# Will this change to a Trainium2 kernel pass its check?

The kernel runs 3 model parts in a row (starcoder3, gmlpb, pe) on the 8 cores of one Trainium2 chip. It is written with Tile and Bass and kept as a source tree under src/, which a build step joins into one file. The check builds it, runs it in the instruction-level simulator with the race detector on, and compares the outputs with a reference. The source before the change passes.

## The change

~~~diff
--- a/src/star/first.py
+++ b/src/star/first.py
@@ -87,10 +87,10 @@
     s.dve.wait(s.m["tables_raw"])
     for i, t in enumerate((s.ga, s.ba)):
         s.m["gab"] = s.dve.mark(s.dve.e.tensor_copy(s.gab[:, i], t))
-def gain(s, p, helper):
+def gain(s, p, turns):
     s.m["h", p] = []
     for k in range(24):
-        e = helper if k % 4 == 3 else s.pool
+        e = turns[k % len(turns)]
         e.wait(s.m["gab"], *(s.m["raw", p, k // 8, c] for c in range((EARLY, TILES - EARLY)[p])))
         h, g, b = s.hT[p][:, k], s.gab[:, 0, k : k + 1], s.gab[:, 1, k : k + 1]
         ins = e.e.activation(h, h, ACT.Identity, bias=b, scale=g) if e is s.act else e.e.tensor_scalar(h, h, g, b, ALU.mult, ALU.add)
--- a/src/star/order.py
+++ b/src/star/order.py
@@ -29,32 +29,33 @@
     first.copy(s, 1, (D, D, D))
     first.squares_on_act(s, 2)
     qkv.own_weights(s)
-    first.gain(s, 0, A)
+    first.gain(s, 0, (s.pool, s.pool, s.pool, A))
     accs = [B(j).take(s.pe) for j in range(4)]
     first.stats_from_sums(s, 2)
     first.normalise(s, 2)
     first.stats(s, 3)
     for k in range(24):
         qkv.chunk(s, 0, k, accs)
+        if k == 2:
+            s.m["tables"] = rope.tables(s, s.raw_tables, s.m["tables_raw"], 5, 64, True, s.wide, s.turn_ring, (s.cos, s.sin))
         if k == 6:
             first.turn(s, 2, s.turn_ring)
             first.copy(s, 2, (A, A, A))
             first.normalise(s, 3)
             first.stats(s, 4)
-        if k == 18:
+            first.normalise(s, 4)
+        if k == 14:
             first.turn(s, 3, s.turn_ring)
             first.copy(s, 3, (A, A, A))
-            vectors.turn(s, s.turn_ring)
+    first.turn(s, 4, s.turn_ring)
+    first.copy(s, 4, (A, D, A))
+    vectors.turn(s, s.turn_ring)
+    s.m["rows_gone"] = [(s.dve, s.dve.n), (s.pe, s.pe.n)]
+    qkv.send_kv(s, 0, *accs[3], B(3))
     out.load(s, s.pid["sp"])
     up.load(s)
-    qkv.send_kv(s, 0, *accs[3], B(3))
-    first.normalise(s, 4)
-    first.turn(s, 4, s.turn_ring)
-    first.copy(s, 4, (A, D, A))
-    s.m["rows_gone"] = [(s.dve, s.dve.n), (s.pe, s.pe.n)]
-    first.gain(s, 1, D)
+    first.gain(s, 1, (D, s.pool, A, D, s.pool, D, A, D))
     qkv.scale_bias(s)
-    s.m["tables"] = rope.tables(s, s.raw_tables, s.m["tables_raw"], 5, 64, True, s.wide, s.turn_ring, (s.cos, s.sin))
     s.preload(ACT.Exp)
     for j in range(3):
         qkv.evacuate(s, 0, j, *accs[j], B(j))
~~~

## Review

The change reorders src/star/order.py and widens gain in src/star/first.py. What does the whole order in src/star/order.py look like before the change, and what stands on each side of the moved lines?

~~~text
$ cat -n src/star/order.py | sed -n '1,80p'
1	from src.common import consts, fold, rope, vectors
2	from src.common.clock import Count
3	from src.common.kit import ACT
4	from src.gmlp import plan as gplan
5	from src.pe import plan as eplan
6	from src.star import attend, down, first, norm2, out, qkv, up
7	from src.star.config import N
8	def front(s):
9	    B = s.banks.ring
10	    s.m["eps"] = s.dve.mark(s.dve.e.memset(s.eps, 1e-5))
11	    first.load_first(s)
12	    _small_loads(s)
13	    s.preload(ACT.Sqrt)
14	    vectors.load(s)
15	    consts.build(s)
16	    fold.build(s)
17	    s.turn_ring = B(5, 6, 7)
18	    first.stats(s, 0)
19	    first.sum_on_act(s, 2)
20	    first.normalise(s, 0)
21	    first.stats(s, 1)
22	    wide, A, D = B(4, 5, 6, 7, 0, 1, 2, 3), s.act, s.dve
23	    first.turn(s, 0, wide)
24	    first.copy(s, 0, (A, A, A))
25	    first.load_rest(s)
26	    first.widen_gain(s)
27	    first.normalise(s, 1)
28	    first.turn(s, 1, wide)
29	    first.copy(s, 1, (D, D, D))
30	    first.squares_on_act(s, 2)
31	    qkv.own_weights(s)
32	    first.gain(s, 0, A)
33	    accs = [B(j).take(s.pe) for j in range(4)]
34	    first.stats_from_sums(s, 2)
35	    first.normalise(s, 2)
36	    first.stats(s, 3)
37	    for k in range(24):
38	        qkv.chunk(s, 0, k, accs)
39	        if k == 6:
40	            first.turn(s, 2, s.turn_ring)
41	            first.copy(s, 2, (A, A, A))
42	            first.normalise(s, 3)
43	            first.stats(s, 4)
44	        if k == 18:
45	            first.turn(s, 3, s.turn_ring)
46	            first.copy(s, 3, (A, A, A))
47	            vectors.turn(s, s.turn_ring)
48	    out.load(s, s.pid["sp"])
49	    up.load(s)
50	    qkv.send_kv(s, 0, *accs[3], B(3))
51	    first.normalise(s, 4)
52	    first.turn(s, 4, s.turn_ring)
53	    first.copy(s, 4, (A, D, A))
54	    s.m["rows_gone"] = [(s.dve, s.dve.n), (s.pe, s.pe.n)]
55	    first.gain(s, 1, D)
56	    qkv.scale_bias(s)
57	    s.m["tables"] = rope.tables(s, s.raw_tables, s.m["tables_raw"], 5, 64, True, s.wide, s.turn_ring, (s.cos, s.sin))
58	    s.preload(ACT.Exp)
59	    for j in range(3):
60	        qkv.evacuate(s, 0, j, *accs[j], B(j))
61	        qkv.rotate(s, 0, j, s.turn_ring)
62	    accs = B(0, 1)
63	    s.score_ring, s.flip_ring, s.mix_ring = B(2, 3, 4), B(5, 6), B(7)
64	    qkv.send_kv(s, 1, *next(qkv.block(s, 1, None, accs)), accs)
65	    units = _units(s)
66	    for j in range(3):
67	        for third, part in enumerate(qkv.block(s, 1, j, accs)):
68	            if third == 0 and j < 2:
69	                qkv.receive_kv(s, j)
70	                qkv.rotate(s, j, None, s.flip_ring)
71	                qkv.turn_v(s, ((0, 1), (2, 3, 4))[j], s.flip_ring)
72	            if (j, third) != (0, 0):
73	                next(units)
74	        qkv.evacuate(s, 1, j, *part, accs)
75	        qkv.rotate(s, 1, j, s.flip_ring)
76	    s.attention = units
77	def _small_loads(s):
78	    raw = Count(s.tc, "tables_raw")
79	    for t, n in ((s.ga, "g_a"), (s.ba, "b_a")):
80	        raw.add(s.act.e.dma_start(out=t, in_=s.ins[N + n].rearrange("(p k) -> p k", p=128)), 16)
~~~

The order is printed: the change moves rope.tables into the chunk loop at k == 2, normalise 4 to k == 6, and out.load and up.load behind send_kv. What do the functions in src/star/first.py read, write, wait on and mark?

~~~text
$ cat -n src/star/first.py | sed -n '1,80p'
1	from src.common.banks import half
2	from src.common.clock import Ring
3	from src.common.kit import BF, F32, ALU, ACT
4	from src.common.plan import region
5	from src.star.config import N, TILES, D, EARLY
6	def place(s):
7	    f, b, d = region(s, "F"), region(s, "B"), region(s, "D")
8	    s.x = Ring([f.take(f"xin{i}", [128, D]) for i in range(4)])
9	    s.wq = b.take("wq", [128, 24, 384])
10	    s.wk, s.wv = s.early.take("wk", [128, 24, 32]), s.early.take("wv", [128, 24, 32])
11	    s.hT = (d.take("hTa", [128, 24, 256]), d.take("hTb", [128, 24, 384]))
12	    s.ln_junk = region(s, "D", 24576).take("ln_junk", [128, D])
13	    s.gab = s.early.take("gab", [128, 2, 24], F32)
14	    s.ln_small = s.early.take("ln_small", [128, TILES, 44], F32)
15	def load_first(s):
16	    s.m["x"], s.m["wq"] = {}, []
17	    for t in range(3):
18	        _load_x(s, t)
19	    by_partition = lambda n: s.ins[N + n].rearrange("(p k) n -> p k n", p=128)
20	    s.m["wkv"] = [s.stream.load(t, by_partition(n)) for t, n in ((s.wk, "w_k"), (s.wv, "w_v"))]
21	    _load_wq(s, 0)
22	def load_rest(s):
23	    _load_x(s, 3)
24	    _load_wq(s, 1)
25	    _load_x(s, 4)
26	    _load_wq(s, 2)
27	    _load_wq(s, 3)
28	def _load_wq(s, g):
29	    k = slice(6 * g, 6 * g + 6)
30	    s.m["wq"] += [s.stream.load(s.wq[:, k], s.ins[N + "w_q"].rearrange("(p k) n -> p k n", p=128)[:, k])] * 6
31	def _load_x(s, t):
32	    i, slot, free = s.x.open()
33	    cuts = (0, D // 2, D) if t == 0 else (0, D)
34	    src = s.ins[N + "x"][t * 128 : (t + 1) * 128, :]
35	    s.m["x"][t] = (i, slot, [s.stream.load(slot[:, a:b], src[:, a:b], free) for a, b in zip(cuts, cuts[1:])])
36	def stats(s, t):
37	    dve, act, (_, x, loaded), sm = s.dve, s.act, s.m["x"][t], s.ln_small[:, t]
38	    for k in range(6):
39	        dve.wait(loaded[-1] if k > 2 else loaded[0])
40	        last = dve.e.bn_stats(sm[:, 6 * k : 6 * k + 6], x[:, k * 512 : (k + 1) * 512])
41	    dve.wait(dve.mark(last))
42	    mv = dve.mark(dve.e.bn_aggr(sm[:, 36:38], sm[:, 0:36].rearrange("p (a b) -> p a b", b=6)))
43	    act.wait(mv, s.m["eps"])
44	    s.m["ln_sd", t] = act.mark(act.e.activation(sm[:, 38:39], sm[:, 37:38], ACT.Sqrt, bias=s.eps, scale=1.0))
45	def sum_on_act(s, t):
46	    act, (_, x, loaded), sm = s.act, s.m["x"][t], s.ln_small[:, t]
47	    act.wait(*loaded)
48	    s.m["ln_sum"] = act.mark(act.e.activation(s.ln_junk, x, ACT.Copy, accum_out=sm[:, 40:41]))
49	def squares_on_act(s, t):
50	    act, (_, x, _), sm = s.act, s.m["x"][t], s.ln_small[:, t]
51	    act.wait(s.m["ln_sum"])
52	    s.m["ln_sums"] = act.mark(act.e.activation(s.ln_junk, x, ACT.Square, accum_out=sm[:, 41:42]))
53	def stats_from_sums(s, t):
54	    dve, act, sm = s.dve, s.act, s.ln_small[:, t]
55	    dve.wait(s.m["ln_sums"])
56	    dve.wait(dve.mark(dve.e.tensor_scalar(sm[:, 36:38], sm[:, 40:42], 1.0 / D, None, ALU.mult)))
57	    minus_var = dve.mark(dve.e.scalar_tensor_tensor(sm[:, 42:43], sm[:, 36:37], sm[:, 36:37], sm[:, 37:38], ALU.mult, ALU.subtract))
58	    act.wait(minus_var)
59	    s.m["ln_sd", t] = act.mark(act.e.activation(sm[:, 38:39], sm[:, 42:43], ACT.Sqrt, bias=s.eps, scale=-1.0))
60	def normalise(s, t):
61	    dve, (i, x, _), sm = s.dve, s.m["x"][t], s.ln_small[:, t]
62	    dve.wait(s.m["ln_sd", t])
63	    dve.wait(dve.mark(dve.e.reciprocal(sm[:, 39:40], sm[:, 38:39])))
64	    for piece in range(3):
65	        c = x[:, piece * 1024 : (piece + 1) * 1024]
66	        s.m["xn", t] = dve.mark(dve.e.tensor_scalar(c, c, sm[:, 36:37], sm[:, 39:40], ALU.subtract, ALU.mult))
67	def turn(s, t, ring):
68	    i, x, _ = s.m["x"][t]
69	    x, s.m["turned", t] = x.rearrange("p (q k) -> p k q", k=24), []
70	    for piece in range(3):
71	        b, ps = ring.take(s.pe)
72	        s.pe.wait(s.m["xn", t], s.m["ident"])
73	        for k in range(8):
74	            last = s.pe.e.transpose(half(ps)[:, k * 128 : (k + 1) * 128], x[:, piece * 8 + k], s.c["ident"])
75	        s.m["turned", t].append((ring, b, ps, s.pe.mark(last)))
76	    s.x.give(i, s.m["turned", t][-1][3])
77	def copy(s, t, clocks):
78	    p, c = (0, t) if t < EARLY else (1, t - EARLY)
79	    for piece, (ring, b, ps, done) in enumerate(s.m["turned", t]):
80	        clock = clocks[piece]
~~~

rope.tables is one of the moved calls, with s.wide and s.turn_ring among its arguments. Which tiles does src/common/rope.py read and write, on which engines and after which waits?

~~~text
$ cat -n src/common/rope.py | sed -n '1,80p'
1	from src.common.banks import half
2	from src.common.kit import ALU
3	def tables(s, raws, loaded, tiles, width, twice, wides, ring, outs):
4	    dve, pe, act, marks = s.dve, s.pe, s.act, []
5	    dve.wait(loaded)
6	    for raw, w in zip(raws, wides):
7	        if twice:
8	            parts = [w[:, :, h * width : (h + 1) * width] for h in range(2)]
9	        else:
10	            v = w.rearrange("p t (h c two) -> p t h c two", h=2, two=2)
11	            parts = [v[:, :, h, :, e] for h in range(2) for e in range(2)]
12	        for part in parts:
13	            mark = dve.mark(dve.e.tensor_copy(part, raw))
14	        marks.append(mark)
15	    for w, out, mark in zip(wides, outs, list(marks)):
16	        b, ps = ring.take(pe)
17	        pe.wait(mark, s.m["ident"])
18	        for t in range(tiles):
19	            last = pe.e.transpose(half(ps)[:, t * 128 : (t + 1) * 128], w[:, t], s.c["ident"])
20	        act.wait(pe.mark(last))
21	        src = half(ps)[:, : tiles * 128].rearrange("f (t p) -> f t p", t=tiles)
22	        marks.append(act.mark(act.e.copy(out.rearrange("f (p t) -> f t p", t=tiles), src)))
23	        ring.give(b, marks[-1])
24	    return marks
25	def apply(s, rot, rot_ready, q, ready, cos, sin, tables, out, ring, temps):
26	    dve, pe, n = s.dve, s.pe, q.shape[1]
27	    b, ps = ring.take(pe)
28	    pe.wait(ready, rot_ready)
29	    turned = pe.mark(pe.e.matmul(ps[:, :n], lhsT=rot, rhs=q, start=True, stop=True))
30	    i, a = temps[0].take(dve)
31	    dve.wait(ready, *tables)
32	    m1 = dve.mark(dve.e.tensor_tensor(a[:, :n], q, cos, ALU.mult))
33	    j, c = temps[1].take(dve)
34	    dve.wait(turned)
35	    m2 = dve.mark(dve.e.tensor_tensor(c[:, :n], ps[:, :n], sin, ALU.mult))
36	    ring.give(b, m2)
37	    dve.wait(m1, m2)
38	    done = dve.mark(dve.e.tensor_tensor(out, a[:, :n], c[:, :n], ALU.add))
39	    temps[0].give(i, done)
40	    temps[1].give(j, done)
41	    return done
~~~

In tables, dve waits for the loaded raws and writes the wides, pe waits for the bank's credit, the dve mark and ident, and act waits for pe and copies to the outs; no wait guards against earlier users of the bytes of wides or outs. Hazards: overlap of those tiles, ring bank order, engine-order cycles, gab marks and rows_gone. How do copy and gain in src/star/first.py end?

~~~text
$ cat -n src/star/first.py | sed -n '77,125p'
77	def copy(s, t, clocks):
78	    p, c = (0, t) if t < EARLY else (1, t - EARLY)
79	    for piece, (ring, b, ps, done) in enumerate(s.m["turned", t]):
80	        clock = clocks[piece]
81	        clock.wait(done, s.m["ln_sums"] if p else None)
82	        out = s.hT[p][:, piece * 8 : piece * 8 + 8, c * 128 : (c + 1) * 128]
83	        src = half(ps).rearrange("p (k t) -> p k t", k=8)
84	        s.m["raw", p, piece, c] = clock.mark(clock.e.copy(out, src) if clock is s.act else clock.e.tensor_copy(out, src))
85	        ring.give(b, s.m["raw", p, piece, c])
86	def widen_gain(s):
87	    s.dve.wait(s.m["tables_raw"])
88	    for i, t in enumerate((s.ga, s.ba)):
89	        s.m["gab"] = s.dve.mark(s.dve.e.tensor_copy(s.gab[:, i], t))
90	def gain(s, p, helper):
91	    s.m["h", p] = []
92	    for k in range(24):
93	        e = helper if k % 4 == 3 else s.pool
94	        e.wait(s.m["gab"], *(s.m["raw", p, k // 8, c] for c in range((EARLY, TILES - EARLY)[p])))
95	        h, g, b = s.hT[p][:, k], s.gab[:, 0, k : k + 1], s.gab[:, 1, k : k + 1]
96	        ins = e.e.activation(h, h, ACT.Identity, bias=b, scale=g) if e is s.act else e.e.tensor_scalar(h, h, g, b, ALU.mult, ALU.add)
97	        s.m["h", p].append(e.mark(ins))
~~~

Lines 77 to 97 show copy waiting on the transposes, and gain waiting on gab and raw marks before marking each k on its own engine. Which lines of src/ use s.wide, s.cos, s.sin, raw_tables, rows_gone, tables or the h marks?

~~~text
$ grep -rnE 's\.wide|"wide|"cos|"sin|s\.cos|s\.sin|raw_tables|rows_gone|"tables|m\["h"|early' src
src/pe/plan.py:41:def load_early(s, after):
src/pe/plan.py:43:    s.m["etab"] = [st.load(r, ins[N + n].rearrange("(p t) w -> p t w", p=128), after) for n, r in zip(("cos", "sin"), s.eraw)]
src/schedule.py:33:    s.cos, s.sin = g.take("cos", [128, 640]), g.take("sin", [128, 640])
src/schedule.py:34:    s.sink = g.take("sink", [128, 1], F32)
src/schedule.py:38:    early = s.early = region(s, "B", 28 * 1024)
src/schedule.py:39:    s.wide = [early.take(f"wide{i}", [128, 5, 128]) for i in range(2)]
src/schedule.py:40:    s.raw_tables = [early.take(n + "_raw", [128, 5, 64]) for n in ("cos", "sin")]
src/star/first.py:10:    s.wk, s.wv = s.early.take("wk", [128, 24, 32]), s.early.take("wv", [128, 24, 32])
src/star/first.py:13:    s.gab = s.early.take("gab", [128, 2, 24], F32)
src/star/first.py:14:    s.ln_small = s.early.take("ln_small", [128, TILES, 44], F32)
src/star/first.py:87:    s.dve.wait(s.m["tables_raw"])
src/star/first.py:91:    s.m["h", p] = []
src/star/first.py:97:        s.m["h", p].append(e.mark(ins))
src/star/order.py:54:    s.m["rows_gone"] = [(s.dve, s.dve.n), (s.pe, s.pe.n)]
src/star/order.py:57:    s.m["tables"] = rope.tables(s, s.raw_tables, s.m["tables_raw"], 5, 64, True, s.wide, s.turn_ring, (s.cos, s.sin))
src/star/order.py:78:    raw = Count(s.tc, "tables_raw")
src/star/order.py:81:    for t, n in zip(s.raw_tables, ("cos", "sin")):
src/star/order.py:82:        s.m["tables_raw"] = raw.add(s.act.e.dma_start(out=t, in_=s.ins[N + n].rearrange("(p t) w -> p t w", p=128)), 16)
src/star/order.py:136:    eplan.load_early(s, up_over)
src/star/attend.py:33:            e.wait(s.m["rows_gone"])
src/star/qkv.py:31:    pe.wait(s.m["h", p][k], s.m["wkv_own"], s.m["wq"][k])
src/star/qkv.py:45:        pe.wait(s.m["h", p][k])
src/star/qkv.py:83:    turned = rope.apply(s, s.c["rot_half"], s.m["rot_half"], q[:, :n], mark, s.cos[:, t0 : t0 + n], s.sin[:, t0 : t0 + n], s.m["tables"], out, ring, [s.rope_a, s.rope_b])
~~~

The grep shows s.wide and raw_tables in the early part of region B at 28 * 1024, and rows_gone waited in src/star/attend.py line 33; the bytes are not settled yet. What does src/star/qkv.py place, wait on and issue, especially send_kv and chunk?

~~~text
$ cat -n src/star/qkv.py | sed -n '1,80p'
1	from src.common import rope
2	from src.common.banks import half
3	from src.common.clock import Ring
4	from src.common.kit import F32, ALU, ACT
5	from src.common.plan import region
6	from src.common.vectors import col
7	from src.star.config import N, SCALE, T, PASSES, EARLY
8	def place(s):
9	    g = s.g
10	    s.q, s.k, s.vT, s.v = (g.take(n, sh) for n, sh in (("q", [128, 3, T]), ("k", [128, T]), ("vT", [128, T]), ("v", [128, 5, 128])))
11	    at = g.at_ - g.first
12	    s.rope_s = Ring([g.take(f"rope_s{i}", [128, 384]) for i in range(4)])
13	    s.rope_a, s.rope_b = (Ring([g.take(f"rope_{n}{i}", [128, 384]) for i in range(2)]) for n in "ab")
14	    s.x2s = region(s, "G", at).take("x2s", [80, 8, 384])
15	    c = region(s, "B", 18432)
16	    s.wkv_own = c.take("wkv_own", [128, 24, 64])
17	    s.kv_own = [c.take(f"kv_own{p}", [128, n // 2]) for p, (_, n) in enumerate(PASSES)]
18	    s.kv_all = [c.take(f"kv_all{p}", [128, 2, 2, n // 2]) for p, (_, n) in enumerate(PASSES)]
19	def own_weights(s):
20	    s.dve.wait(*s.m["wkv"])
21	    for i, w in enumerate((s.wk, s.wv)):
22	        s.m["wkv_own"] = s.dve.mark(s.dve.e.tensor_copy(s.wkv_own[:, :, 32 * i : 32 * i + 32], w))
23	def _kv(s, p, k, ps):
24	    n = PASSES[p][1] // 2
25	    w = s.wkv_own[:, k]
26	    for h in range(2):
27	        last = s.pe.e.matmul(ps[64 * h : 64 * h + 64, :n], lhsT=w, rhs=s.hT[p][:, k, h * n : (h + 1) * n], start=k == 0, stop=k == 23)
28	    return last
29	def chunk(s, p, k, accs):
30	    pe = s.pe
31	    pe.wait(s.m["h", p][k], s.m["wkv_own"], s.m["wq"][k])
32	    n = PASSES[p][1]
33	    last = _kv(s, p, k, accs[3][1])
34	    if k == 23:
35	        s.m["kv", p] = pe.mark(last)
36	    for j in range(3):
37	        last = pe.e.matmul(accs[j][1][:, :n], lhsT=s.wq[:, k, j * 128 : (j + 1) * 128], rhs=s.hT[p][:, k], start=k == 0, stop=k == 23)
38	        if k == 23:
39	            s.m["acc", p, j] = pe.mark(last)
40	def block(s, p, j, ring):
41	    pe = s.pe
42	    n = PASSES[p][1]
43	    i, ps = ring.take(pe)
44	    for k in range(24):
45	        pe.wait(s.m["h", p][k])
46	        if j is None:
47	            last = _kv(s, p, k, ps)
48	        else:
49	            last = pe.e.matmul(ps[:, :n], lhsT=s.wq[:, k, j * 128 : (j + 1) * 128], rhs=s.hT[p][:, k], start=k == 0, stop=k == 23)
50	        if j is not None and k % 8 == 7 and k < 23:
51	            yield
52	    s.m[("kv", p) if j is None else ("acc", p, j)] = pe.mark(last)
53	    yield i, ps
54	def send_kv(s, p, i, ps, ring):
55	    n = PASSES[p][1] // 2
56	    s.dve.wait(s.m["kv", p])
57	    mark = s.dve.mark(s.dve.e.tensor_copy(s.kv_own[p], ps[:, :n]))
58	    ring.give(i, mark)
59	    def parts_of(rank):
60	        to = slice(32 * (rank % 4), 32 * (rank % 4) + 32)
61	        return [(s.kv_all[p][to, v, h], s.kv_own[p][64 * h + 32 * v : 64 * h + 32 * v + 32, :]) for v in range(2) for h in range(2)]
62	    s.m["kv_all", p] = s.exchange.to_group(f"kv{p}", parts_of, [mark])
63	    s.m["kv_read", p] = s.exchange.read
64	def receive_kv(s, p):
65	    act, (t0, n) = s.act, PASSES[p]
66	    act.wait(s.m["kv_all", p], s.m["vec"])
67	    whole = s.kv_all[p].rearrange("p v h t -> p v (h t)")
68	    slot, k = s.rope_s.take(act)
69	    mark = act.mark(act.e.activation(k[:, :n], whole[:, 0], ACT.Identity, bias=col(s, N + "b_k"), scale=1.0))
70	    s.m["raw_qk", p, None] = (slot, k, mark)
71	    s.m["vT", p] = act.mark(act.e.activation(s.vT[:, t0 : t0 + n], whole[:, 1], ACT.Identity, bias=col(s, N + "b_v"), scale=1.0))
72	def evacuate(s, p, j, i, ps, ring):
73	    n, act = PASSES[p][1], s.act
74	    act.wait(s.m["acc", p, j], s.m["vec"])
75	    slot, q = s.rope_s.take(act)
76	    mark = act.mark(act.e.activation(q[:, :n], ps[:, :n], ACT.Identity, bias=s.bq_scaled[:, j : j + 1], scale=SCALE))
77	    ring.give(i, mark)
78	    s.m["raw_qk", p, j] = (slot, q, mark)
79	def rotate(s, p, j, ring):
80	    slot, q, mark = s.m["raw_qk", p, j]
~~~

Lines 15 to 18 of src/star/qkv.py put wkv_own, kv_own and kv_all from 18432 in region B; chunk reads hT and wq under the h, wkv_own and wq marks. The neighbours of wide and hT inside src/star/ are still open. Which tiles do the files in src/star/ place, and in which regions?

~~~text
$ grep -rnE 'region\(s|\.take\(f?"|\.take\(n' src/star
src/star/down.py:8:    s.wd = region(s, "B").take("wd", [128, 6, D])
src/star/down.py:9:    e = region(s, "E")
src/star/down.py:10:    one = e.take("part1", [128, TILES, 1024])
src/star/down.py:11:    s.bd80 = region(s, "E").take("bd80", [80, D])
src/star/down.py:12:    s.part = [region(s, "E", 10240).take("part0", [128, TILES, 512]), one, e.take("part2", [128, TILES, 1536])]
src/star/down.py:13:    s.got = [region(s, "G", s.xown_byte).take("got0", [128, TILES, 512])]
src/star/down.py:14:    d = region(s, "D")
src/star/down.py:15:    s.got += [d.take(f"got{j}", [128, TILES, 512]) for j in range(1, 6)]
src/star/down.py:16:    s.y0 = region(s, "C").take("y0", [80, D])
src/star/first.py:7:    f, b, d = region(s, "F"), region(s, "B"), region(s, "D")
src/star/first.py:8:    s.x = Ring([f.take(f"xin{i}", [128, D]) for i in range(4)])
src/star/first.py:9:    s.wq = b.take("wq", [128, 24, 384])
src/star/first.py:10:    s.wk, s.wv = s.early.take("wk", [128, 24, 32]), s.early.take("wv", [128, 24, 32])
src/star/first.py:11:    s.hT = (d.take("hTa", [128, 24, 256]), d.take("hTb", [128, 24, 384]))
src/star/first.py:12:    s.ln_junk = region(s, "D", 24576).take("ln_junk", [128, D])
src/star/first.py:13:    s.gab = s.early.take("gab", [128, 2, 24], F32)
src/star/first.py:14:    s.ln_small = s.early.take("ln_small", [128, TILES, 44], F32)
src/star/norm2.py:9:    t = region(s, "G", 2304, 2304 + 2560)
src/star/norm2.py:10:    s.norm_st = t.take("norm_st", [128, TILES, 2], F32)
src/star/norm2.py:11:    s.norm_got = [t.take(f"norm_got{i}", [128, 8, 2], F32) for i in range(TILES)]
src/star/norm2.py:12:    s.norm_c = [t.take(f"norm_c{i}", [128, 7], F32) for i in range(TILES)]
src/star/norm2.py:13:    s.hn = Ring([t.take(f"hn{i}", [128, 384]) for i in range(2)])
src/star/norm2.py:14:    s.hown = [s.g.take(f"hown{i}", [128, 3, 128]) for i in range(TILES)]
src/star/norm2.py:15:    s.h2 = region(s, "D").take("h2", [128, TILES, 8, 3, 128])
src/star/up.py:6:    s.wu = region(s, "A").take("wu", [128, 24, 768])
src/star/up.py:7:    q = region(s, "G", s.q_byte)
src/star/up.py:8:    s.hid = q.take("hid", [128, 6, T])
src/star/attend.py:7:    f = region(s, "F")
src/star/attend.py:9:    s.pT = Ring([f.take(f"pT{i}", [128, 4, 3, 128]) for i in range(2)])
src/star/attend.py:10:    s.mix = [f.take(f"mix{t}", [128, 3, 128]) for t in range(TILES)]
src/star/attend.py:11:    e = region(s, "E")
src/star/attend.py:12:    s.mixall = [e.take(f"mixall{t}", [128, 8, 3, 128]) for t in range(TILES)]
src/star/qkv.py:10:    s.q, s.k, s.vT, s.v = (g.take(n, sh) for n, sh in (("q", [128, 3, T]), ("k", [128, T]), ("vT", [128, T]), ("v", [128, 5, 128])))
src/star/qkv.py:12:    s.rope_s = Ring([g.take(f"rope_s{i}", [128, 384]) for i in range(4)])
src/star/qkv.py:13:    s.rope_a, s.rope_b = (Ring([g.take(f"rope_{n}{i}", [128, 384]) for i in range(2)]) for n in "ab")
src/star/qkv.py:14:    s.x2s = region(s, "G", at).take("x2s", [80, 8, 384])
src/star/qkv.py:15:    c = region(s, "B", 18432)
src/star/qkv.py:16:    s.wkv_own = c.take("wkv_own", [128, 24, 64])
src/star/qkv.py:17:    s.kv_own = [c.take(f"kv_own{p}", [128, n // 2]) for p, (_, n) in enumerate(PASSES)]
src/star/qkv.py:18:    s.kv_all = [c.take(f"kv_all{p}", [128, 2, 2, n // 2]) for p, (_, n) in enumerate(PASSES)]
(47 lines in all)
~~~

Lines 9 to 14 of src/star/first.py put hTa and hTb in D and ln_junk at 24576 of D, inside hTb. What does src/common/banks.py hold in take and give?

~~~text
$ grep -rnE . src/common/banks.py
1:from src.common.kit import BF
2:class Banks:
3:    def __init__(self, arena):
4:        self.ap = [b[:, :] for b in arena.banks]
5:        self.credit = [[] for _ in self.ap]
6:    def ring(self, *ids):
7:        return BankRing(self, ids)
8:class BankRing:
9:    def __init__(self, banks, ids):
10:        self.banks, self.ids, self.n = banks, ids, 0
11:    def take(self, clock):
12:        i = self.ids[self.n % len(self.ids)]
13:        self.n += 1
14:        marks, self.banks.credit[i] = self.banks.credit[i], None
15:        assert marks is not None, "the bank's last reader comes later in the program"
16:        clock.wait(*marks)
17:        return i, self.banks.ap[i]
18:    def give(self, i, *marks):
19:        self.banks.credit[i] = [*(self.banks.credit[i] or []), *marks]
20:def half(bank):
21:    return bank.bitcast(BF)
~~~

Take asserts a bank was given back and waits on its credit; turn_ring 5, 6, 7 takes and gives in program order in the changed order too. How do waits and marks work in src/common/clock.py, so that the mixed engines in gain and the own-engine waits can be judged?

~~~text
$ cat -n src/common/clock.py | sed -n '1,80p'
1	class Count:
2	    def __init__(self, tc, name):
3	        self.name, self.sem, self.n = name, tc.alloc_semaphore(name), 0
4	    def add(self, ins, by=1):
5	        ins.then_inc(self.sem, by)
6	        return self.expect(by)
7	    def expect(self, by):
8	        self.n += by
9	        return (self, self.n)
10	class Clock(Count):
11	    def __init__(self, tc, engine, name):
12	        super().__init__(tc, name)
13	        self.e, self.seen = engine, {}
14	    def wait(self, *marks):
15	        for mark in marks:
16	            if mark is None:
17	                continue
18	            if isinstance(mark, list):
19	                self.wait(*mark)
20	                continue
21	            count, n = mark
22	            if self.seen.get(count.name, 0) < n:
23	                self.e.wait_ge(count.sem, n)
24	                self.seen[count.name] = n
25	    def mark(self, ins):
26	        return self.add(ins)
27	class Ring:
28	    def __init__(self, slots):
29	        self.slots, self.credit, self.n = slots, [[] for _ in slots], 0
30	    def take(self, clock):
31	        i, slot, marks = self.open()
32	        clock.wait(*marks)
33	        return i, slot
34	    def open(self):
35	        i = self.n % len(self.slots)
36	        self.n += 1
37	        marks, self.credit[i] = self.credit[i], None
38	        assert marks is not None, "the slot's last readers come later in the program"
39	        return i, self.slots[i], marks
40	    def give(self, i, *marks):
41	        self.credit[i] = [*(self.credit[i] or []), *marks]
~~~

Clock.wait skips a wait already seen on the same engine, and marks count by one per engine, so gain 1 on mixed engines gives marks of three counters. Region B is refilled by wd and D by h2, over gab, wide and hT: what orders the later write of wd over gab in src/star/order.py after line 76?

~~~text
$ cat -n src/star/order.py | sed -n '77,140p'
77	def _small_loads(s):
78	    raw = Count(s.tc, "tables_raw")
79	    for t, n in ((s.ga, "g_a"), (s.ba, "b_a")):
80	        raw.add(s.act.e.dma_start(out=t, in_=s.ins[N + n].rearrange("(p k) -> p k", p=128)), 16)
81	    for t, n in zip(s.raw_tables, ("cos", "sin")):
82	        s.m["tables_raw"] = raw.add(s.act.e.dma_start(out=t, in_=s.ins[N + n].rearrange("(p t) w -> p t w", p=128)), 16)
83	def _units(s):
84	    for u in range(18):
85	        if u < 15:
86	            attend.scores(s, u, s.score_ring)
87	            attend.start(s, u, s.score_ring)
88	        if u >= 3 and u % 3 == 2:
89	            attend.product(s, (u - 5) // 3, s.mix_ring)
90	            attend.send(s, (u - 5) // 3)
91	        if 1 <= u < 16:
92	            attend.finish(s, u - 1)
93	        if 2 <= u < 17:
94	            attend.turn(s, u - 2, s.flip_ring)
95	        yield
96	def back(s):
97	    B = s.banks.ring
98	    wo = B(0, 1)
99	    for t in range(5):
100	        for third, _ in enumerate(out.tile(s, t, wo)):
101	            next(s.attention, None)
102	            if t in (2, 3) and third == 0:
103	                norm2.turn(s, t - 2, s.flip_ring)
104	        norm2.send_stats(s, t)
105	        if t:
106	            norm2.normalise(s, t - 1)
107	    s.preload(ACT.Gelu_apprx_tanh)
108	    s.m["mixall_read"] = [(s.pe, s.pe.n)]
109	    attention_over = [(s.pe, s.pe.n), (s.dve, s.dve.n), (s.act, s.act.n), (s.pool, s.pool.n), *s.m["mix_read"]]
110	    ring = B(2, 3, 4)
111	    norm2.turn(s, 2, s.flip_ring)
112	    up.block(s, 0, 0, ring)
113	    norm2.turn(s, 3, s.flip_ring)
114	    norm2.normalise(s, 4)
115	    up.block(s, 0, 1, ring)
116	    up.block(s, 0, 2, ring)
117	    norm2.turn(s, 4, s.flip_ring)
118	    down.send_residual(s)
119	    for m in range(3, 6):
120	        up.block(s, 0, m, ring)
121	    down.load(s, [s.m["h2", 4], *s.m["mixall_read"], *(s.m["acc", 1, j] for j in range(3)), s.m["vT", 1], s.m["kv_read", 1]])
122	    gplan.load_first(s, attention_over)
123	    down.add_bias(s)
124	    s.down_ring = B(5, 6, 7, 0)
125	    for m in range(6):
126	        up.block(s, 1, m, ring)
127	        if m == 4:
128	            for t in range(2):
129	                down.partial(s, 0, t, s.down_ring, (s.dve, s.act)[t % 2])
130	            down.send(s, 0, 0, 2)
131	    up_over = [(s.pe, s.pe.n), (s.act, s.act.n)]
132	    for t in (2, 3):
133	        down.partial(s, 0, t, s.down_ring, (s.dve, s.act)[t % 2])
134	    down.send(s, 0, 2, 2)
135	    gplan.load_second(s, up_over, s.m["got", 0])
136	    eplan.load_early(s, up_over)
137	    s.bulk = iter([(0, 4)] + [(j, t) for j in range(1, 6) for t in range(5)])
138	    fill(s, 1)
139	    down.send(s, 0, 4, 1)
140	    fill(s, 2)
~~~

Down.load waits on the acc 1 marks, whose pe blocks wait on each h mark, so the gab reads stay ordered before wd. Evacuate reads bq_scaled with waits on acc and vec; where does scale_bias write it, on which engine and with which mark, now that tables no longer stands between?

~~~text
$ cat -n src/star/qkv.py | sed -n '72,125p'
72	def evacuate(s, p, j, i, ps, ring):
73	    n, act = PASSES[p][1], s.act
74	    act.wait(s.m["acc", p, j], s.m["vec"])
75	    slot, q = s.rope_s.take(act)
76	    mark = act.mark(act.e.activation(q[:, :n], ps[:, :n], ACT.Identity, bias=s.bq_scaled[:, j : j + 1], scale=SCALE))
77	    ring.give(i, mark)
78	    s.m["raw_qk", p, j] = (slot, q, mark)
79	def rotate(s, p, j, ring):
80	    slot, q, mark = s.m["raw_qk", p, j]
81	    t0, n = PASSES[p]
82	    out = s.k[:, t0 : t0 + n] if j is None else s.q[:, j, t0 : t0 + n]
83	    turned = rope.apply(s, s.c["rot_half"], s.m["rot_half"], q[:, :n], mark, s.cos[:, t0 : t0 + n], s.sin[:, t0 : t0 + n], s.m["tables"], out, ring, [s.rope_a, s.rope_b])
84	    s.rope_s.give(slot, turned)
85	    s.m["qk", p, j] = turned
86	def scale_bias(s):
87	    s.dve.wait(s.m["vec"])
88	    s.m["vec"] = s.dve.mark(s.dve.e.tensor_scalar(s.bq_scaled, s.vec_cols[:, s.vec_at[N + "b_q"] :][:, :3], SCALE, None, ALU.mult))
89	def turn_v(s, tiles, ring):
90	    p = 0 if tiles[0] < EARLY else 1
91	    i, ps = ring.take(s.pe)
92	    s.pe.wait(s.m["vT", p])
93	    for c, t in enumerate(tiles):
94	        last = s.pe.e.transpose(half(ps)[:, c * 128 : (c + 1) * 128], s.vT[:, t * 128 : (t + 1) * 128], s.c["ident"])
95	    done = s.pe.mark(last)
96	    s.dve.wait(done)
97	    n = len(tiles)
98	    mark = s.dve.mark(s.dve.e.tensor_copy(s.v[:, tiles[0] : tiles[0] + n], half(ps)[:, : n * 128].rearrange("p (t f) -> p t f", t=n)))
99	    ring.give(i, mark)
100	    for t in tiles:
101	        s.m["v", t] = mark
~~~

Scale_bias overwrites the vec mark with its own dve mark, so evacuate waits for bq_scaled without the old path through tables. Attention writes pT and mix over xin in F; does each writer in src/star/attend.py wait for rows_gone, or did some rely on tables having waited on dve?

~~~text
$ cat -n src/star/attend.py | sed -n '1,80p'
1	from src.common import softmax
2	from src.common.clock import Ring
3	from src.common.plan import region
4	from src.star.config import TILES, EARLY
5	UNITS = [(t, h) for t in range(TILES) for h in range(3)]
6	def place(s):
7	    f = region(s, "F")
8	    s.soft = softmax.rings(f, "sm", 512)
9	    s.pT = Ring([f.take(f"pT{i}", [128, 4, 3, 128]) for i in range(2)])
10	    s.mix = [f.take(f"mix{t}", [128, 3, 128]) for t in range(TILES)]
11	    e = region(s, "E")
12	    s.mixall = [e.take(f"mixall{t}", [128, 8, 3, 128]) for t in range(TILES)]
13	    s.m["mix_read"] = []
14	def span(t):
15	    first = 0 if t < 4 else 1
16	    return first, t + 1 - first
17	def scores(s, u, ring):
18	    t, h = UNITS[u]
19	    r0, nb = span(t)
20	    n, pe = nb * 128, s.pe
21	    b, ps = ring.take(pe)
22	    need = [s.m["qk", p, j] for p in range(1 if t < EARLY else 2) for j in (None, h)]
23	    pe.wait(*need, s.m["diag"], s.m["edge"], s.m["ident"])
24	    pe.e.matmul(ps[:, :n], lhsT=s.q[:, h, t * 128 : (t + 1) * 128], rhs=s.k[:, r0 * 128 : r0 * 128 + n], start=True, stop=False)
25	    if t >= 3:
26	        pe.e.matmul(ps[:, :128], lhsT=s.c["ident"], rhs=s.c["edge"], start=False, stop=False)
27	    last = pe.e.matmul(ps[:, n - 128 : n], lhsT=s.c["ident"], rhs=s.c["diag"], start=False, stop=True)
28	    s.m["s", u] = (b, ps, n, pe.mark(last))
29	def start(s, u, ring):
30	    b, ps, n, mark = s.m["s", u]
31	    if u == 0:
32	        for e in (s.dve, s.act):
33	            e.wait(s.m["rows_gone"])
34	    s.m["started", u] = softmax.start(s, b, ps, n, mark, ring, s.soft)
35	def finish(s, u):
36	    s.m["p", u] = softmax.finish(s, s.m["started", u], s.soft)
37	def turn(s, u, ring):
38	    t, h = UNITS[u]
39	    clock = s.dve if u % 2 and t < EARLY else s.act
40	    if h == 0:
41	        s.pT_now, s.m["pT"] = s.pT.open(), []
42	    i, pT, credit = s.pT_now
43	    clock.wait(*credit)
44	    nb = span(t)[1]
45	    s.m["pT"].append(softmax.turn(s, *s.m["p", u], nb, pT[:, :nb, h], ring, clock, s.soft))
46	def product(s, t, ring):
47	    r0, nb = span(t)
48	    pe = s.pe
49	    slot, pT, _ = s.pT_now
50	    b, ps = ring.take(pe)
51	    pe.wait(*s.m["pT"], *(s.m["v", r0 + k] for k in range(nb)))
52	    for k in range(nb):
53	        last = pe.e.matmul(ps[:, :384], lhsT=s.v[:, r0 + k], rhs=pT[:, k], start=k == 0, stop=k == nb - 1)
54	    done = pe.mark(last)
55	    s.pT.give(slot, done)
56	    s.dve.wait(done)
57	    mark = s.dve.mark(s.dve.e.tensor_copy(s.mix[t], ps[:, :384].rearrange("p (h t) -> p h t", h=3)))
58	    ring.give(b, mark)
59	    s.m["mix", t] = mark
60	def send(s, t):
61	    s.m["mixall", t] = s.exchange.gather(f"mix{t}", s.mixall[t], s.mix[t], "R p h t -> S p R h t", [s.m["mix", t]])
62	    s.m["mix_read"].append(s.exchange.read)
~~~

Lines 31 to 33 of src/star/attend.py make dve and act wait for rows_gone, whose counts still follow turn 4 and normalise 4 in the new order. Does the check of the changed kernel pass?

## Verdict

1. The change moves rope.tables to k == 2, normalise 4 to k == 6 and turn 3 to k == 14, puts send_kv after turn 4, and spreads gain 1 over dve, pool and act.
2. Memory: wide and raw_tables lie in B from 28672, past kv_all. ln_junk lies inside hTb, and copy waits for ln_sums when it writes hTb (first.py 81).
3. Banks: tables, turns 2 to 4, vectors and rotate take from turn_ring in program order; each take waits on the credit given before (banks.py 11 to 19).
4. Gain 1: for each k the engine waits for gab and the raw marks of that k's piece (first.py 94), and pe waits for every h mark (qkv.py 45). down.load waits for acc 1, so wd cannot overtake a gab read.
5. Weightiest risk: tables used to make act wait on dve after scale_bias. scale_bias replaces the vec mark (qkv.py 88) and evacuate waits for it (74), so bq_scaled stays ordered. rotate passes the tables marks to dve (rope.py 31).
6. rows_gone still follows normalise 4 and turn 4; dve and act wait for it (attend.py 33).
7. The moved waits name marks emitted earlier, so no cycle is seen. It likely passes.

Forecast: passes.

## The check

~~~text
tile_stack_starcoder3_gmlpb_pe.py: 39 modules, 1748 lines
Relative error of output 0 in the simulator: 5.228e-03
Relative error of output 1 in the simulator: 7.730e-03
Relative error of output 2 in the simulator: 8.410e-03
1 passed
~~~

## What the pass rests on

The check passed, with errors of 5.228e-03, 7.730e-03 and 8.410e-03, as the verdict said was likely. The pass does not show why, so the weightiest guard named there is removed: does evacuate still find bq_scaled ordered if scale_bias no longer replaces the vec mark?

The mark that scale_bias stores as vec in src/star/qkv.py line 88 guards the dve write of bq_scaled against the act read in evacuate, line 76. Before the change, the act copies of tables waited through pe for dve copies issued after scale_bias and gave the same order; the move to k == 2 took that away. With the old mark from vectors.turn, act waits for vec_cols but not for bq_scaled, so the write and the first pass-0 read should be unordered.

~~~diff
--- a/src/star/qkv.py
+++ b/src/star/qkv.py
@@ -85,7 +85,7 @@
     s.m["qk", p, j] = turned
 def scale_bias(s):
     s.dve.wait(s.m["vec"])
-    s.m["vec"] = s.dve.mark(s.dve.e.tensor_scalar(s.bq_scaled, s.vec_cols[:, s.vec_at[N + "b_q"] :][:, :3], SCALE, None, ALU.mult))
+    s.dve.mark(s.dve.e.tensor_scalar(s.bq_scaled, s.vec_cols[:, s.vec_at[N + "b_q"] :][:, :3], SCALE, None, ALU.mult))
 def turn_v(s, tiles, ring):
     p = 0 if tiles[0] < EARLY else 1
     i, ps = ring.take(s.pe)
~~~

The check should fail with a RaceCondition on bq_scaled between the dve tensor_scalar in scale_bias and the act activation in evacuate; if act runs first, an uninitialized read of bq_scaled is the likely other message.

~~~text
tile_stack_starcoder3_gmlpb_pe.py: 39 modules, 1748 lines
E   concourse.bass_interp.WorkerRaceCondition: Worker process crashed during simulation: 1 (exit code 1), 2 (exit code 1), 3 (exit code 1), 4 (exit code 1), 5 (exit code 1), 6 (exit code 1), 7 (exit code 1), 8 (exit code 1)
E   Worker 1 raised bass_rust.RaceCondition: Single-core race (core 0)
E   READ(timed_kernel/bq_scaled_115) without proper synchronization with prior op WRITE(timed_kernel/bq_scaled_115) which is DVE instruction #78, but this READ is only synchronized with DVE instructions through #64.
E   Prior Instruction I-10152 : DVE TensorScalarPtr wait:S[dve]>=44 out=[dt.float32@timed_kernel/bq_scaled_115_set:[[3, 128], [1, 3]]] in=[dt.float32@timed_kernel/vec_cols_109_set:[[128, 128], [1, 3]], 0.088388348] op0=AluOpType.mult reverse0=False op1=AluOpType.bypass reverse1=False apply_transpose=False is_tensor_scalar_addr=False is_scalar_tensor_tensor=False is_tensor_tensor_scan=False negate_second_output=False  update:S[dve]++1 layer=timed_kernel
E   Current Instruction I-10155 : ACT Activation wait:S[dve]>=44 out=[dt.bfloat16@timed_kernel/rope_s0_162_set:[[384, 128], [1, 256]]] in=[dt.float32@bank0_set:[[512, 128], [1, 256]], dt.float32@timed_kernel/bq_scaled_115_set:[[3, 128], [1, 1]], 0.088388348, 0] func=ActivationFunctionType.Identity  update:S[act]++1 layer=timed_kernel
E   Prior WRITE AP: PhysicalAccessPattern(ap=[[3, 128], [1, 3]], offset=0, dtype=dt.float32, dynamic_ap_info=None, memref='timed_kernel/bq_scaled_115', memsetref='timed_kernel/bq_scaled_115_set', shape_register=None, bass_ap=None)
E   Current READ AP: PhysicalAccessPattern(ap=[[3, 128], [1, 1]], offset=0, dtype=dt.float32, dynamic_ap_info=None, memref='timed_kernel/bq_scaled_115', memsetref='timed_kernel/bq_scaled_115_set', shape_register=None, bass_ap=None)
E   Shadow view of prior WRITE:591
E   Shadow view of current READ:594
E   Prior Instruction Traceback:
E     File "test_sim_stack_starcoder3_gmlpb_pe.py", line 1161, in test_tile_stack_starcoder3_gmlpb_pe
E       _rtest()
E     File "test_sim_stack_starcoder3_gmlpb_pe.py", line 867, in test_tile_stack_starcoder3_gmlpb_pe
E       _ret = tile_stack_starcoder3_gmlpb_pe_kernel(tc, ins, outs)
E     File "src/main.py:17, in tile_stack_starcoder3_gmlpb_pe_kernel
E       schedule__run(tc, {k: whole(v) for k, v in ins.items()}, [whole(o) for o in outs])
E     File "src/schedule.py:22, in schedule__run
E       star_order__front(s)
E     File "src/star/order.py:58, in star_order__front
E       star_qkv__scale_bias(s)
E     File "src/star/qkv.py:88, in star_qkv__scale_bias
E       s.dve.mark(s.dve.e.tensor_scalar(s.bq_scaled, s.vec_cols[:, s.vec_at[star_config__N + "b_q"] :][:, :3], star_config__SCALE, None, common_kit__ALU.mult))
E   Current Instruction Traceback:
E     File "test_sim_stack_starcoder3_gmlpb_pe.py", line 1161, in test_tile_stack_starcoder3_gmlpb_pe
E       _rtest()
E     File "test_sim_stack_starcoder3_gmlpb_pe.py", line 867, in test_tile_stack_starcoder3_gmlpb_pe
E       _ret = tile_stack_starcoder3_gmlpb_pe_kernel(tc, ins, outs)
E     File "src/main.py:17, in tile_stack_starcoder3_gmlpb_pe_kernel
E       schedule__run(tc, {k: whole(v) for k, v in ins.items()}, [whole(o) for o in outs])
E     File "src/schedule.py:22, in schedule__run
E       star_order__front(s)
E     File "src/star/order.py:61, in star_order__front
E       star_qkv__evacuate(s, 0, j, *accs[j], B(j))
E     File "src/star/qkv.py:76, in star_qkv__evacuate
E       mark = act.mark(act.e.activation(q[:, :n], ps[:, :n], common_kit__ACT.Identity, bias=s.bq_scaled[:, j : j + 1], scale=star_config__SCALE))
E   caused by RuntimeError: in instruction I-10155: OpDebugInfo(OpDebugInfoData { op_name: None, tensorizer_id: None, filename: Some("tile_stack_starcoder3_gmlpb_pe.py"), lineno: Some(986), bass_funcname: Some("star_qkv__evacuate"), kernel_name: Some("test_tile_stack_starcoder3_gmlpb_pe:timed_kernel"), 
E   (The other workers' errors are in this exception's `raised`, and on stderr.)
1 failed
~~~

## Why

scale_bias (src/star/qkv.py line 88) writes bq_scaled on dve and stores its mark as vec; evacuate makes act wait for vec (line 74) before the read in line 76. With the mark no longer stored, the changed kernel failed with a RaceCondition on bq_scaled: the write was DVE instruction #78, the read synchronized only through #64. Before the change, rope.tables stood after scale_bias and also made act wait, through pe, for later dve copies; no run removed the mark from that order. Nor do the runs isolate the other guards of the pass: gab, the h marks, rows_gone and the turn_ring credits. Before the change and in the version that passed, act waited in evacuate for the mark of the dve write of bq_scaled; without that wait the changed order raced.

Read before the verdict: src/star/order.py:1-80, src/star/first.py:1-80, src/common/rope.py:1-80, src/star/first.py:77-125, src/star/qkv.py:1-80, src/common/clock.py:1-80, src/star/order.py:77-140, src/star/qkv.py:72-125, src/star/attend.py:1-80.
